# Will this change to a Trainium2 kernel pass its check?

The kernel runs 3 model parts in a row (unet, rnnt, qwen05) on the 8 cores of one Trainium2 chip. It is written with Tile and Bass and kept as a source tree under src/, which a build step joins into one file. The check builds it, runs it in the instruction-level simulator with the race detector on, and compares the outputs with a reference. The source before the change passes.

## The change

~~~diff
--- a/src/unet/attention.py
+++ b/src/unet/attention.py
@@ -1,20 +1,22 @@
 from src.common.matmul import accumulate
 from src.common.shapes import ACT, BF16, D, P
 from src.common.softmax import divided, exponents, turn
-from src.unet.config import HEADS, OWN, ROWS, RUNS, TILES
+from src.unet.config import OWN, ROWS, RUNS, TILES
 class Attention:
     def __init__(self, k, q, k_all, v_all, vec):
         self.k, self.q, self.k_all, self.v_all, self.vec = k, q, k_all, v_all, vec
         self.mix, self.p, self.tot, self.pt = k.sb("mix", [P, TILES, OWN], BF16), {}, {}, {}
-    def scores(self, h):
-        k, (j, half) = self.k, divmod(h, 2)
-        part = slice(half * D, half * D + D)
-        keys = self.k_all[part, :, j * OWN : (j + 1) * OWN].rearrange("p r (i s) -> p i r s", i=RUNS)
-        ps = k.ps("s_ps", [OWN, RUNS, 8, 16], h)
+    def scores(self, j):
+        k, keys = self.k, self.k_all[:, :, j * OWN : (j + 1) * OWN].rearrange("p r (i s) -> p i r s", i=RUNS)
+        ps = [k.ps("s_ps", [OWN, RUNS, 8, 16], half) for half in range(2)]
         for lo, hi in ((0, 4), (4, RUNS)):
-            k.nc.tensor.matmul(ps[:, lo:hi], lhsT=self.q[part, j, :], rhs=keys[:, lo:hi], start=True, stop=True)
-        self.p[h] = k.sb(f"p{h % 3}", [OWN, ROWS], BF16)
-        self.tot[h] = exponents(k, "u", ps[:].rearrange("q i r s -> q (i r s)"), self.p[h][:], h % 3)
+            for half in range(2):
+                part = slice(half * D, half * D + D)
+                k.nc.tensor.matmul(ps[half][:, lo:hi], lhsT=self.q[part, j, :], rhs=keys[part, lo:hi], start=True, stop=True)
+        for half in range(2):
+            h = 2 * j + half
+            self.p[h] = k.sb(f"p{h % 4}", [OWN, ROWS], BF16)
+            self.tot[h] = exponents(k, "u", ps[half][:].rearrange("q i r s -> q (i r s)"), self.p[h][:], h % 4)
     def turned(self, h):
         k = self.k
         k.nc.vector.reciprocal(out=self.tot[h][:], in_=self.tot[h][:])
@@ -35,12 +37,11 @@
             k.nc.tensor.transpose(ps[:], self.pair[:].rearrange("q a d -> q (a d)"), k.consts.ident[:OWN, :OWN])
             k.nc.scalar.activation(out=self.mix[:, j, :], in_=ps[:], func=ACT.Identity, bias=self.vec["b_v"][:, j : j + 1], scale=1.0)
     def run(self):
-        for step in range(HEADS + 2):
-            if step < HEADS:
-                self.scores(step)
-            if 1 <= step <= HEADS:
-                self.turned(step - 1)
-            if step >= 2:
-                self.mixed(step - 2)
+        for j in range(TILES + 1):
+            if j < TILES:
+                self.scores(j)
+            for h in (2 * j - 2, 2 * j - 1) if j else ():
+                self.turned(h)
+                self.mixed(h)
         return self.mix
 
--- a/src/unet/plan.py
+++ b/src/unet/plan.py
@@ -5,7 +5,7 @@
 LATE = [
     ("groups", 3840), ("gn_sums", 64), ("gn_own", 64), ("gn_all", 512), ("gn_tot", 64), ("gn_a", 32), ("gn_b", 32), ("gn_t", 32), ("cbias", 32),
     ("x2", 1920), ("h3", 960), ("k_own", 960), ("v_own", 1280), ("q_own", 960), ("k_all", 7680), ("v_all", 7680),
-    ("p0", 1536), ("p1", 1536), ("p2", 1536), ("pt0", 1152), ("pt1", 1152), ("u_max0", 32), ("u_sum0", 32), ("u_max1", 32), ("u_sum1", 32), ("u_max2", 32), ("u_sum2", 32), ("mix", 960), ("pair0", 256), ("pair1", 256), ("rows0", 1280),
+    ("p0", 1536), ("p1", 1536), ("p2", 1536), ("p3", 1536), ("pt0", 1152), ("pt1", 1152), ("u_max0", 32), ("u_sum0", 32), ("u_max1", 32), ("u_sum1", 32), ("u_max2", 32), ("u_sum2", 32), ("u_max3", 32), ("u_sum3", 32), ("mix", 960), ("pair0", 256), ("pair1", 256), ("rows0", 1280),
 ]
 PLAN = lay(SHARED[0] + sum(size for _, size in FIRST), SHARED[1], EARLY) | lay(*REST, LATE)
 PLAN["mask_f"], PLAN["trig_rows"] = PLAN["mix"], PLAN["q_own"]
~~~

## Review

The diff moves the unet attention from one head per step to one pair of heads per step. This read asks how turned and mixed in src/unet/attention.py use p, tot, pt, pair and the PSUM slots, since those hunks are only partly shown in the diff.

~~~text
$ cat -n src/unet/attention.py | sed -n '1,50p'
1	from src.common.matmul import accumulate
2	from src.common.shapes import ACT, BF16, D, P
3	from src.common.softmax import divided, exponents, turn
4	from src.unet.config import HEADS, OWN, ROWS, RUNS, TILES
5	class Attention:
6	    def __init__(self, k, q, k_all, v_all, vec):
7	        self.k, self.q, self.k_all, self.v_all, self.vec = k, q, k_all, v_all, vec
8	        self.mix, self.p, self.tot, self.pt = k.sb("mix", [P, TILES, OWN], BF16), {}, {}, {}
9	    def scores(self, h):
10	        k, (j, half) = self.k, divmod(h, 2)
11	        part = slice(half * D, half * D + D)
12	        keys = self.k_all[part, :, j * OWN : (j + 1) * OWN].rearrange("p r (i s) -> p i r s", i=RUNS)
13	        ps = k.ps("s_ps", [OWN, RUNS, 8, 16], h)
14	        for lo, hi in ((0, 4), (4, RUNS)):
15	            k.nc.tensor.matmul(ps[:, lo:hi], lhsT=self.q[part, j, :], rhs=keys[:, lo:hi], start=True, stop=True)
16	        self.p[h] = k.sb(f"p{h % 3}", [OWN, ROWS], BF16)
17	        self.tot[h] = exponents(k, "u", ps[:].rearrange("q i r s -> q (i r s)"), self.p[h][:], h % 3)
18	    def turned(self, h):
19	        k = self.k
20	        k.nc.vector.reciprocal(out=self.tot[h][:], in_=self.tot[h][:])
21	        self.pt[h] = k.sb(f"pt{h % 2}", [P, RUNS, OWN], BF16)
22	        turn(k, self.p.pop(h), RUNS, k.ps("pt_ps", [P, RUNS, OWN], h, dtype=BF16), self.pt[h],
23	             k.nc.vector.tensor_copy if h % 2 else k.nc.scalar.copy)
24	    def mixed(self, h):
25	        k, (j, half) = self.k, divmod(h, 2)
26	        ps = k.ps("mix_ps", [OWN, D])
27	        first = accumulate(k.nc, ps[:], ((self.pt[h][:, i, :], self.v_all[:, i, h * D : h * D + D]) for i in range(RUNS)))
28	        if h == 0:
29	            k.stream.window("values", first)
30	        if half == 0:
31	            self.pair = k.sb(f"pair{j % 2}", [OWN, 2, D], BF16)
32	        divided(k, self.pair[:, half, :], ps[:], self.tot.pop(h)[:])
33	        if half:
34	            ps = k.ps("pair_ps", [P, OWN], dtype=BF16)
35	            k.nc.tensor.transpose(ps[:], self.pair[:].rearrange("q a d -> q (a d)"), k.consts.ident[:OWN, :OWN])
36	            k.nc.scalar.activation(out=self.mix[:, j, :], in_=ps[:], func=ACT.Identity, bias=self.vec["b_v"][:, j : j + 1], scale=1.0)
37	    def run(self):
38	        for step in range(HEADS + 2):
39	            if step < HEADS:
40	                self.scores(step)
41	            if 1 <= step <= HEADS:
42	                self.turned(step - 1)
43	            if step >= 2:
44	                self.mixed(step - 2)
45	        return self.mix
~~~

Lines 9 to 45 show the old loop running scores, turned and mixed for three different heads, with p by h modulo 3 and PSUM index h. The diff also edits src/unet/plan.py. This read asks for the LATE sizes and what bound lay is given.

~~~text
$ cat -n src/unet/plan.py | sed -n '1,40p'
1	from src.common.arena import lay
2	from src.qwen.plan import REST, SHARED
3	from src.rnnt.plan import FIRST
4	EARLY = [("x_rows", 1280), ("h_c1", 1200), ("y1", 2160), ("h_c2", 1080), ("member", 1280), ("gn_sq", 384), ("xT", 1200)]
5	LATE = [
6	    ("groups", 3840), ("gn_sums", 64), ("gn_own", 64), ("gn_all", 512), ("gn_tot", 64), ("gn_a", 32), ("gn_b", 32), ("gn_t", 32), ("cbias", 32),
7	    ("x2", 1920), ("h3", 960), ("k_own", 960), ("v_own", 1280), ("q_own", 960), ("k_all", 7680), ("v_all", 7680),
8	    ("p0", 1536), ("p1", 1536), ("p2", 1536), ("pt0", 1152), ("pt1", 1152), ("u_max0", 32), ("u_sum0", 32), ("u_max1", 32), ("u_sum1", 32), ("u_max2", 32), ("u_sum2", 32), ("mix", 960), ("pair0", 256), ("pair1", 256), ("rows0", 1280),
9	]
10	PLAN = lay(SHARED[0] + sum(size for _, size in FIRST), SHARED[1], EARLY) | lay(*REST, LATE)
11	PLAN["mask_f"], PLAN["trig_rows"] = PLAN["mix"], PLAN["q_own"]
~~~

The attention lines printed before use the PSUM names s_ps, pt_ps, mix_ps and pair_ps, and the helpers exponents, turn and divided. This search asks where those names, lay, SHARED and REST, and the methods sb and ps are defined or placed in src/.

~~~text
$ grep -rnE 's_ps|pt_ps|mix_ps|pair_ps|def lay|SHARED|REST|def (sb|ps)\b|def (exponents|turn|divided)|Attention\(' src
src/qwen/layer.py:29:        attention = Attention(k, h, q, self.keys[l][: h + 1], self.values[l][: h + 1], self.tables)
src/qwen/project.py:9:    return column_sums(k, "rms_ps", sq, n)
src/qwen/plan.py:2:SHARED = ACTS[0], ACTS[0] + 14976
src/qwen/plan.py:3:REST = SHARED[1], ACTS[1]
src/qwen/plan.py:11:PLAN = lay(*SHARED, [(f"{name}{h}", 3584) for h in range(2) for name in ("part", "parts")]) | lay(*REST, ITEMS)
src/qwen/attention.py:21:        w, ps = h * EACH + i, k.ps("qs_ps", [ROWS, WINDOWS, CORES, RUN], GROUPS * i + g)
src/qwen/attention.py:29:    def turned(self, i, g):
src/qwen/attention.py:33:        turn(k, self.p.pop((i, g)), self.h * EACH + i + 1, k.ps("qpt_ps", [P, WINDOWS, ROWS], dtype=BF16), self.pt[i, g],
src/qwen/attention.py:37:        ps, pair = k.ps("qmix_ps", [ROWS, GROUPS, D]), k.sb(f"q_pair{self.h}", [ROWS, GROUPS, D], BF16)
src/banks.py:2:    "x_ps": (6,), "groups_ps": (0, 1, 2, 3), "vec_ps": (7,), "hc_ps": (6,), "trig_ps": (6,), "out_ps": (7,), "warm_ps": (5,),
src/banks.py:4:    "s_ps": (0, 2), "pt_ps": (4, 5), "mix_ps": (6,), "pair_ps": (7,), "o_ps": (0, 1, 2, 3),
src/banks.py:6:    "kv_ps": (5,), "rms_ps": (6, 5), "krot_ps": (6,), "q_ps": (7,), "qrot_ps": (6,),
src/banks.py:7:    "vt_ps": (6,), "qs_ps": (4, 5, 2, 3), "qpt_ps": (6,), "qmix_ps": (7,), "qback_ps": (7,), "qo_ps": (4,),
src/common/output.py:7:    def turn(self, y):
src/common/arena.py:6:def lay(start, end, items):
src/common/arena.py:15:    def sb(self, name, shape, dtype=F32, at=None):
src/common/arena.py:18:    def ps(self, name, shape, n=0, dtype=F32):
src/common/groupnorm.py:16:        ps = k.ps("groups_ps", [P, 3, P], j)
src/common/softmax.py:2:def exponents(k, name, scores, p, slot):
src/common/softmax.py:8:def turn(k, p, blocks, ps, out, copy):
src/common/softmax.py:13:def divided(k, out, mixed, tot):
src/common/kernel.py:8:    def sb(self, *args, **kw):
src/common/kernel.py:10:    def ps(self, *args, **kw):
src/rnnt/mlp.py:14:def layer_norm(k, x, vec):
src/rnnt/plan.py:2:from src.qwen.plan import SHARED
src/rnnt/plan.py:7:PLAN = lay(*SHARED, ITEMS)
src/unet/layer.py:33:        return finish(k, x2, Attention(k, q, k_all, v_all, vec).run(), vec)
src/unet/plan.py:2:from src.qwen.plan import REST, SHARED
src/unet/plan.py:10:PLAN = lay(SHARED[0] + sum(size for _, size in FIRST), SHARED[1], EARLY) | lay(*REST, LATE)
src/unet/attention.py:13:        ps = k.ps("s_ps", [OWN, RUNS, 8, 16], h)
src/unet/attention.py:18:    def turned(self, h):
src/unet/attention.py:22:        turn(k, self.p.pop(h), RUNS, k.ps("pt_ps", [P, RUNS, OWN], h, dtype=BF16), self.pt[h],
src/unet/attention.py:26:        ps = k.ps("mix_ps", [OWN, D])
src/unet/attention.py:34:            ps = k.ps("pair_ps", [P, OWN], dtype=BF16)
src/unet/resnet.py:9:def turned_rows(k, x_rows):
~~~

plan.py lines 5 to 11 place LATE by lay inside REST, and mask_f and trig_rows alias mix and q_own; those lines did not show whether the sizes fit. The search pointed to src/common/arena.py lines 6 to 18. This read asks how lay assigns offsets and what bound it checks.

~~~text
$ cat -n src/common/arena.py | sed -n '1,50p'
1	from src.common.shapes import F32, P, nbytes
2	RING = 0, 154368
3	KEEP = 154368, 158528
4	ACTS = 158528, 212480
5	BANK = 2048
6	def lay(start, end, items):
7	    out, at = {}, start
8	    for name, size in items:
9	        out[name], at = at, at + (size + 31) // 32 * 32
10	    assert at <= end, f"plan needs {at - end} bytes more"
11	    return out
12	class Arena:
13	    def __init__(self, sbuf, psum, plan, banks):
14	        self.sbuf, self.psum, self.plan, self.banks = sbuf, psum, plan, banks
15	    def sb(self, name, shape, dtype=F32, at=None):
16	        at = self.plan[name] if at is None else at
17	        return self.sbuf.tile(list(shape), dtype, name=name, tag=name, offset=at)
18	    def ps(self, name, shape, n=0, dtype=F32):
19	        cols, bank = 1, self.banks[name][n % len(self.banks[name])]
20	        for size in shape[1:]:
21	            cols *= size
22	        assert shape[0] <= P and bank * BANK + cols * nbytes(dtype) <= 8 * BANK, name
23	        return self.psum.tile(list(shape), dtype, name=name, tag=f"{name}{bank}", offset=bank * BANK)
~~~

The search pointed to src/common/softmax.py lines 2, 8 and 13 for exponents, turn and divided. This read asks which tiles exponents makes from name and slot, which engines write and read the totals, and what becomes of the tile that it returns.

~~~text
$ cat -n src/common/softmax.py | sed -n '1,30p'
1	from src.common.shapes import ACT, ALU, AX, F32
2	def exponents(k, name, scores, p, slot):
3	    nc, rows = k.nc, scores.shape[0]
4	    low, tot = (k.sb(f"{name}_{n}{slot}", [rows, 1], F32) for n in ("max", "sum"))
5	    nc.vector.tensor_reduce(out=low[:], in_=scores, axis=AX.X, op=ALU.max, negate=True)
6	    nc.scalar.activation(out=p, in_=scores, func=ACT.Exp, bias=low[:], scale=1.0, accum_out=tot[:])
7	    return tot
8	def turn(k, p, blocks, ps, out, copy):
9	    rows = p.shape[0]
10	    for b in range(blocks):
11	        k.nc.tensor.transpose(ps[:, b, :], p[:, b * 128 : b * 128 + 128], k.consts.ident[:rows, :rows])
12	    copy(out[:, :blocks, :], ps[:, :blocks, :])
13	def divided(k, out, mixed, tot):
14	    k.nc.vector.tensor_scalar(out=out, in0=mixed, scalar1=tot, scalar2=None, op0=ALU.mult)
~~~

The search showed in src/qwen/plan.py line 2 that SHARED spans 14976 from ACTS[0] and in line 3 that REST runs from SHARED[1] to ACTS[1]. This read asks what else lies in REST beside the LATE tiles.

~~~text
$ cat -n src/qwen/plan.py | sed -n '1,30p'
1	from src.common.arena import ACTS, lay
2	SHARED = ACTS[0], ACTS[0] + 14976
3	REST = SHARED[1], ACTS[1]
4	ITEMS = []
5	for h in range(2):
6	    ITEMS += [(f"{name}{h}", size) for name, size in (
7	        ("q_xa", 896), ("q_xb", 896), ("q_xg", 896), ("q_sq", 448), ("q_v", 128), ("q_y", 128), ("q_t", 128), ("q_h", 448),
8	        ("kv_t", 256), ("kv_b", 128), ("k_cos", 128), ("k_sin", 128), ("kv_send", 128), ("kv_all", 1024), ("v_keys", 512),
9	        ("q_q", 448), ("q_mix", 448), ("q_pair", 256), ("h_all", 3584), ("hid", 2560), ("qp", 1024), ("qpt", 896), ("qw_max0", 32), ("qw_sum0", 32), ("qw_max1", 32), ("qw_sum1", 32), ("gate", 1024), ("rows1", 1280))]
10	ITEMS += [("q_f", 896), ("q_b", 448), ("q_cos", 896), ("q_sin", 896)]
11	PLAN = lay(*SHARED, [(f"{name}{h}", 3584) for h in range(2) for name in ("part", "parts")]) | lay(*REST, ITEMS)
12	for h in range(2):
13	    PLAN[f"q_out{h}"] = PLAN[f"q_h{h}"]
14	    PLAN[f"rows2{h}"] = PLAN[f"h_all{h}"]
15	    PLAN[f"v_flat{h}"] = PLAN[f"q_xg{h}"]
16	    for g in range(2):
17	        PLAN[f"qp{h}0{g}"], PLAN[f"qp{h}1{g}"] = PLAN[f"qp{g}"], PLAN[f"hid{h}"] + 1024 * g
18	PLAN["last_rows"] = PLAN["q_xa0"]
~~~

No bound fails: REST is 212480-158528-14976=38976 and LATE sums to 35968, or 37568 with 1536+64 more. REST also holds q_f, q_b, q_cos and q_sin; two ITEMS blocks of 17920 put q_cos at 35840+896+448=37184, while rows0 would now end at 37568. Which code makes these tiles and mask_f, rows0, trig_rows?

~~~text
$ grep -rnE 'q_f|q_b"|q_cos|q_sin|rows0|mask_f|trig_rows|rows\{|at=|window|last_rows|Tables\(|tables' src
src/qwen/layer.py:11:        self.tables = load.Tables(k, pid)
src/qwen/layer.py:14:        self.tables.prepare(self.k)
src/qwen/layer.py:15:        self.vec = self.tables.vec
src/qwen/layer.py:24:        self.queries[h], self.every[h] = yield from project_half(self.k, l, h, self.x[h], self.vec, self.tables)
src/qwen/layer.py:28:        k.stream.window(f"keys{l}{h}", first)
src/qwen/layer.py:29:        attention = Attention(k, h, q, self.keys[l][: h + 1], self.values[l][: h + 1], self.tables)
src/qwen/feed.py:27:        k.stream.window(f"units{l}{h}_{m}", mm)
src/qwen/project.py:34:    f, lo, hi = k.sb("q_f", [P, PER, OWN], F32), slice(0, D), slice(D, P)
src/qwen/project.py:40:    f, b, q = pair_heads(k, ps, factor), k.sb("q_b", [P, PER, OWN], BF16), k.sb(f"q_q{h}", [P, EACH, PER, RUN], BF16)
src/qwen/project.py:43:    rotate(k, ("q_cos", "q_sin"), b[:], trig[:, 2:4], rot, rot_ps[:], q[:].rearrange("p i m s -> p m i s"),
src/qwen/project.py:46:def project_half(k, l, h, x, vec, tables):
src/qwen/project.py:54:    trig = tables.trig[:, :, h * OWN : (h + 1) * OWN]
src/qwen/project.py:55:    every = keys_values(k, l, h, kv_ps, factor, vec, trig, tables.rot)
src/qwen/project.py:60:    q = queries(k, l, h, q_ps, factor, vec, trig, tables.rot)
src/qwen/plan.py:10:ITEMS += [("q_f", 896), ("q_b", 448), ("q_cos", 896), ("q_sin", 896)]
src/qwen/plan.py:18:PLAN["last_rows"] = PLAN["q_xa0"]
src/qwen/attention.py:14:    def __init__(self, k, h, q, keys, values, tables):
src/qwen/attention.py:17:        self.spread, self.mask = tables.spread[:].rearrange("s m t -> s (m t)"), tables.mask[:].rearrange("s (r t) -> s r t", r=CORES)
src/qwen/load.py:21:def trig_rows(k, pid):
src/qwen/load.py:22:    rows = k.sb("trig_rows", [WINDOWS * RUN, 2, 4, 32], BF16)
src/qwen/load.py:25:    return batch(k, "trig_rows", rows, dmas, [k.nc.sync])
src/qwen/load.py:38:    dram, rows = k.nc.inline_tensor(table, name="qwen_mask"), k.sb("mask_f", [RUN, P], F32)
src/qwen/load.py:56:        self.vec_rows, self.trig_rows, self.mask_rows = vectors(k), trig_rows(k, pid), mask_rows(k, pid)
src/qwen/load.py:58:        self.vec, self.trig, self.rot = columns(k, "qwen_vec", self.vec_rows), trig(k, self.trig_rows), rotation(k)
src/schedule.py:10:from src.windows import WINDOWS
src/schedule.py:23:        y0, rows0 = unet.run()
src/schedule.py:26:        rows0.turn(y0)
src/schedule.py:27:        rows0.send()
src/schedule.py:48:    for rows in (rows0, *rnnt.rows, rows2):
src/common/output.py:6:        self.k, self.n, self.part, self.own, self.ch, self.name = k, n, part, own, ch, f"rows{n}{part}"
src/common/output.py:22:        every = self.k.sb("last_rows", [self.own, CORES, self.ch], BF16)
src/common/arena.py:15:    def sb(self, name, shape, dtype=F32, at=None):
src/common/stream.py:23:    def __init__(self, k, loads, windows):
src/common/stream.py:25:        self.loads, self.windows = {load.name: load for load in loads}, dict(windows)
src/common/stream.py:27:    def window(self, name, gate=None):
src/common/stream.py:28:        for load in self.windows.pop(name, "").split():
src/common/stream.py:32:        w = self.tiles[load.name] = k.sb("w_" + load.name, [P, load.tiles, load.n], BF16, at=PLACES[load.name])
src/common/exchange.py:4:    _send(k, dst, src, stream, sizes, repeat=pattern)
src/unet/layer.py:16:        k.stream.window("start")
src/unet/plan.py:8:    ("p0", 1536), ("p1", 1536), ("p2", 1536), ("pt0", 1152), ("pt1", 1152), ("u_max0", 32), ("u_sum0", 32), ("u_max1", 32), ("u_sum1", 32), ("u_max2", 32), ("u_sum2", 32), ("mix", 960), ("pair0", 256), ("pair1", 256), ("rows0", 1280),
(45 lines in all)
~~~

The grep shows q_f, q_b, q_cos and q_sin made in src/qwen/project.py, mask_f and trig_rows made in src/qwen/load.py lines 22 and 38, and rows0 turned and sent from src/schedule.py lines 23 to 27. In which program order do the unet, the tables, the rows0 send, and the qwen layers run?

~~~text
$ cat -n src/schedule.py | sed -n '1,60p'
1	from src.common.consts import Consts
2	from src.common.order import by_hand, through
3	from src.common.stream import Stream
4	from src.qwen.layer import Qwen
5	from src.qwen.load import loads as qwen_loads
6	from src.rnnt.layer import Rnnt
7	from src.rnnt.load import loads as rnnt_loads
8	from src.unet.layer import Unet
9	from src.unet.load import loads as unet_loads
10	from src.windows import WINDOWS
11	A, B = 0, 1
12	def run(k):
13	    pid = k.nc.partition_id()
14	    k.stream = Stream(k, unet_loads(k.ins) + rnnt_loads(k.ins) + qwen_loads(k.ins), WINDOWS)
15	    with by_hand(k):
16	        k.consts = Consts(k)
17	        unet, rnnt, qwen = Unet(k, pid), Rnnt(k, pid), Qwen(k, pid)
18	        unet.begin()
19	        unet.prepare()
20	        unet.first()
21	        rnnt.prepare()
22	        qwen.prepare()
23	        y0, rows0 = unet.run()
24	        rnnt.begin(y0)
25	        rnnt.steps(0, 2)
26	        rows0.turn(y0)
27	        rows0.send()
28	        through(rnnt.finish(A))
29	        qwen.begin(A, rnnt.y1[A])
30	        projections = qwen.project(0, A)
31	        next(projections), next(projections)
32	        rnnt.steps(2, 4)
33	        through(projections)
34	    through(qwen.attend(0, A))
35	    through(rnnt.finish(B))
36	    qwen.begin(B, rnnt.y1[B])
37	    through(qwen.side(0, B))
38	    through(qwen.feed(0, A))
39	    for rows in rnnt.rows:
40	        rows.send()
41	    through(qwen.side(1, A))
42	    through(qwen.feed(0, B))
43	    through(qwen.side(1, B))
44	    through(qwen.feed(1, A))
45	    rows2 = qwen.result(A)
46	    through(qwen.feed(1, B))
47	    rows2.send()
48	    for rows in (rows0, *rnnt.rows, rows2):
49	        rows.store(k.nc.sync, qwen.first["units11"])
50	    qwen.result(B).finish([k.nc.sync, k.nc.scalar])
~~~

The grep showed output rows named rows0 in src/common/output.py line 6 and a last_rows tile in line 22, but not how long rows0 stays live. This read asks what reads rows0 when it is sent.

~~~text
$ cat -n src/common/output.py | sed -n '1,40p'
1	from src.common.exchange import gather
2	from src.common.order import behind
3	from src.common.shapes import BF16, CORES, P, RUN
4	class Rows:
5	    def __init__(self, k, n, part, own, ch):
6	        self.k, self.n, self.part, self.own, self.ch, self.name = k, n, part, own, ch, f"rows{n}{part}"
7	    def turn(self, y):
8	        k, tiles = self.k, self.ch // P
9	        self.rows = k.sb(self.name, [self.own, self.ch], BF16)
10	        ps = k.ps("out_ps", [self.own, tiles, P], dtype=BF16)
11	        for t in range(tiles):
12	            k.nc.tensor.transpose(ps[:, t, :], y[:, t, :], k.consts.ident[:])
13	        k.nc.vector.tensor_copy(self.rows[:], ps[:].rearrange("p t c -> p (t c)"))
14	    def send(self):
15	        self.every = self.k.nc.dram_tensor(self.name, [self.own // RUN, CORES, RUN, self.ch], BF16)
16	        gather(self.k, self.every[:, :, :, :], self.rows[:], "R (i s) c -> S i R s c", stream=self.name, s=RUN)
17	    def store(self, engine, after=None):
18	        first = self.own * CORES * int(self.part or 0)
19	        out = self.k.outs[self.n][first : first + self.own * CORES, :].rearrange("(i r s) c -> i r s c", r=CORES, s=RUN)
20	        behind(self.k, engine.dma_start(out=out, in_=self.every[:, :, :, :]).ins, after)
21	    def finish(self, engines):
22	        every = self.k.sb("last_rows", [self.own, CORES, self.ch], BF16)
23	        gather(self.k, every[:], self.rows[:], "R p c -> S p R c", stream=self.name)
24	        out = self.k.outs[self.n][self.own * CORES * int(self.part or 0) :, :].rearrange("(i r s) c -> i s r c", r=CORES, s=RUN)
25	        for i in range(self.own // RUN):
26	            engines[i % len(engines)].dma_start(out=out[i], in_=every[i * RUN : (i + 1) * RUN])
~~~

schedule.py lines 22 to 33 put qwen.prepare before unet.run, and rows0.send in line 27 before qwen.project in line 30, all under by_hand; output.py lines 14 to 16 pass rows0 to gather, but do not show what ends its use. Does by_hand, imported from src/common/order.py, fix each engine to program order, and does it drop tile waits?

~~~text
$ cat -n src/common/order.py | sed -n '1,50p'
1	from contextlib import contextmanager
2	from concourse import mybir
3	SYNC = mybir.DependencyInfo(mybir.DependencyClass.Sync, mybir.DependencyReason.DATA)
4	QUEUE = mybir.DependencyInfo(mybir.DependencyClass.NoSync, mybir.DependencyReason.SCHED_ONLY)
5	def behind(k, ins, other):
6	    if other is not None:
7	        k.tc.add_manual_dep(ins, other.ins.name, SYNC, reason="held back")
8	def queued(k, ins, other):
9	    if other is not None and not k.by_hand:
10	        k.tc.add_manual_dep(ins, other.ins.name, QUEUE, reason="queued")
11	@contextmanager
12	def by_hand(k):
13	    e = mybir.EngineType
14	    with k.tc.manual_schedule(engines={e.PE, e.Activation, e.DVE, e.SP}):
15	        k.by_hand = True
16	        yield
17	        k.by_hand = False
18	def through(chain):
19	    for _ in chain:
20	        pass
~~~

output.py lines 14 to 16 and arena.py line 17 leave open what happens when tiles of different tags share bytes at explicit offsets, as mask_f and mix or rows0 and q_cos would. Which lines of docs/ say whether Tile orders a new tile behind the accesses of overlapping older tiles?

~~~text
$ grep -rnE '[Oo]verlap|offset=|row group|tile_position|released' docs
(library or docs, not printed)
~~~

order.py lines 12 to 16 put PE, Activation, DVE and SP under manual_schedule and show no dropped waits. The docs grep pointed to docs/trainium-docs/programming-models/02-tile.md lines 48 to 61 on tiles with offsets. Which earlier tiles does a first write wait for, and what happens on later use of an old tile?

~~~text
$ cat -n docs/trainium-docs/programming-models/02-tile.md | sed -n '44,120p'
(library or docs, not printed)
~~~

02-tile.md lines 48 and 62 to 63 answer for overlap: the first write of a tile placed with offset= waits for the last use of tiles written earlier on its bytes, and a single instruction that writes one tile while it reads a different one sharing those bytes is refused at the compile as a deadlock; manual_schedule is not explained in those lines. Not read: src/common/exchange.py, src/common/stream.py, src/qwen/project.py. Does the changed kernel pass the check?

## Verdict

1. The change issues scores for both heads of a pair, then turned and mixed for the previous pair; it adds p3, u_max3 and u_sum3.
2. Size: REST is 212480-158528-14976=38976; LATE is 35968+1536+64=37568, so the assert in arena.py line 10 holds.
3. Slots: scores(j) writes slots 2j and 2j+1 modulo 4, while the pending heads 2j-2 and 2j-1 hold the other two. The old modulo 3 kept three heads. softmax.py lines 4 to 7 give each slot its own max and sum; pt and pair are consumed by mixed in order.
4. PSUM: 768 fp32 columns are 3072 bytes, so s_ps takes banks 0-1 and 2-3 (banks.py line 4). The interleaved halves write different banks; pt_ps, mix_ps and pair_ps lie in 4 to 7.
5. Placement, the heaviest risk: rows0 moves from 34688-35968 to 36288-37568, onto q_f, q_b and q_cos; before, it shared 128 bytes with q_f. schedule.py lines 27 and 30 send it before projection, and 02-tile.md line 48 adds the wait. mask_f stays on mix, prepared before unet.run. Whether gather's read is seen by Tile is open, weighed as likely tracked.
6. Order: each use in attention follows its producer in call order. The gate of the values window, attention.py line 29, comes after one more scores; stream.py was not read, so this is open, likely only timing.

Forecast: passes.

## The check

~~~text
tile_stack_unet_rnnt_qwen05.py: 41 modules, 1220 lines
Relative error of output 0 in the simulator: 2.867e-03
Relative error of output 1 in the simulator: 3.722e-03
Relative error of output 2 in the simulator: 4.186e-03
1 passed
~~~

## What the pass rests on

The run answers that the changed kernel passes. The slot count rests on attention.py and softmax.py lines 4 to 7: exp of head 3 and the copy of pt for head 0 are both on the scalar engine, and divided for head 0 reads its sum. Does manual_schedule keep call order on each listed engine, per docs/?

~~~text
$ grep -rnE 'manual_schedule|Manual schedule|Deadlock detected|waiting for tile slot' docs/trainium-docs/programming-models/02-tile.md
(library or docs, not printed)
~~~

The diff sets slot h modulo 4 for both p and the call of exponents. This read asks for the exact lines of the changed src/unet/attention.py where the slot is chosen, and the call order of scores, turned and mixed that follows in run.

~~~text
$ cat -n src/unet/attention.py | sed -n '9,47p'
9	    def scores(self, j):
10	        k, keys = self.k, self.k_all[:, :, j * OWN : (j + 1) * OWN].rearrange("p r (i s) -> p i r s", i=RUNS)
11	        ps = [k.ps("s_ps", [OWN, RUNS, 8, 16], half) for half in range(2)]
12	        for lo, hi in ((0, 4), (4, RUNS)):
13	            for half in range(2):
14	                part = slice(half * D, half * D + D)
15	                k.nc.tensor.matmul(ps[half][:, lo:hi], lhsT=self.q[part, j, :], rhs=keys[part, lo:hi], start=True, stop=True)
16	        for half in range(2):
17	            h = 2 * j + half
18	            self.p[h] = k.sb(f"p{h % 4}", [OWN, ROWS], BF16)
19	            self.tot[h] = exponents(k, "u", ps[half][:].rearrange("q i r s -> q (i r s)"), self.p[h][:], h % 4)
20	    def turned(self, h):
21	        k = self.k
22	        k.nc.vector.reciprocal(out=self.tot[h][:], in_=self.tot[h][:])
23	        self.pt[h] = k.sb(f"pt{h % 2}", [P, RUNS, OWN], BF16)
24	        turn(k, self.p.pop(h), RUNS, k.ps("pt_ps", [P, RUNS, OWN], h, dtype=BF16), self.pt[h],
25	             k.nc.vector.tensor_copy if h % 2 else k.nc.scalar.copy)
26	    def mixed(self, h):
27	        k, (j, half) = self.k, divmod(h, 2)
28	        ps = k.ps("mix_ps", [OWN, D])
29	        first = accumulate(k.nc, ps[:], ((self.pt[h][:, i, :], self.v_all[:, i, h * D : h * D + D]) for i in range(RUNS)))
30	        if h == 0:
31	            k.stream.window("values", first)
32	        if half == 0:
33	            self.pair = k.sb(f"pair{j % 2}", [OWN, 2, D], BF16)
34	        divided(k, self.pair[:, half, :], ps[:], self.tot.pop(h)[:])
35	        if half:
36	            ps = k.ps("pair_ps", [P, OWN], dtype=BF16)
37	            k.nc.tensor.transpose(ps[:], self.pair[:].rearrange("q a d -> q (a d)"), k.consts.ident[:OWN, :OWN])
38	            k.nc.scalar.activation(out=self.mix[:, j, :], in_=ps[:], func=ACT.Identity, bias=self.vec["b_v"][:, j : j + 1], scale=1.0)
39	    def run(self):
40	        for j in range(TILES + 1):
41	            if j < TILES:
42	                self.scores(j)
43	            for h in (2 * j - 2, 2 * j - 1) if j else ():
44	                self.turned(h)
45	                self.mixed(h)
46	        return self.mix
~~~

02-tile.md lines 184 and 206 answer yes: inside the region each listed engine keeps its written order, and the compile stops with a deadlock if the slot for one instruction can be freed by nothing but a later instruction of the same engine. Lines 16 to 19 and 39 to 45 of attention.py show both scores before turned and mixed. What does the build do when the sums have three slots in place of four?

The fourth sum slot, chosen by h % 4 in attention.py line 19, keeps u_sum of head 0 apart from that of head 3. With three slots, exp of head 3 on the scalar engine must wait for divided of head 0, the last use of u_sum0. That needs the head 0 value matmuls, hence pt of head 0, copied by scalar.copy, which is written after exp of head 3 on the same engine. The manual order forbids moving the copy ahead, so the waits should form a cycle.

~~~diff
--- a/src/unet/attention.py
+++ b/src/unet/attention.py
@@ -16,7 +16,7 @@
         for half in range(2):
             h = 2 * j + half
             self.p[h] = k.sb(f"p{h % 4}", [OWN, ROWS], BF16)
-            self.tot[h] = exponents(k, "u", ps[half][:].rearrange("q i r s -> q (i r s)"), self.p[h][:], h % 4)
+            self.tot[h] = exponents(k, "u", ps[half][:].rearrange("q i r s -> q (i r s)"), self.p[h][:], h % 3)
     def turned(self, h):
         k = self.k
         k.nc.vector.reciprocal(out=self.tot[h][:], in_=self.tot[h][:])
~~~

Likely a deadlock at the build: Tile's scheduler should stop with a message about a tile slot, likely naming u_sum0, with the scalar engine's exp of head 3 (softmax.py line 6) among the stuck instructions.

~~~text
tile_stack_unet_rnnt_qwen05.py: 41 modules, 1220 lines
E   concourse.bass_interp.DeadlockException: Deadlock detected!
E   Tile kv_all0_1887 (needed by I-1889, InstRemoteDMABroadcastHostgenTriggerAnt from src/common/exchange.py:8) is waiting for a slot of tag 'kv_all0' (without tag= or offset=, a tile's tag is its name) of pool 'arena' (bufs=1); live tiles on the bytes of that tag's free slots: x2_575.
E   Tile kv_all1_2632 (needed by I-2634, InstRemoteDMABroadcastHostgenTriggerAnt from src/common/exchange.py:8) is waiting for a slot of tag 'kv_all1' (without tag= or offset=, a tile's tag is its name) of pool 'arena' (bufs=1); live tiles on the bytes of that tag's free slots: v_all_774.
E   Tile w_qwen_gate1_3425 (needed by I-4467, InstRemoteWaitInc from src/common/stream.py:35) is waiting for a slot of tag 'w_qwen_gate1' (without tag= or offset=, a tile's tag is its name) of pool 'arena' (bufs=1); live tiles on the bytes of that tag's free slots: w_rnnt_in_930.
E   Tile h_all0_2391 (needed by I-2393, InstRemoteDMABroadcastHostgenTriggerAnt from src/common/exchange.py:8) is waiting for a slot of tag 'h_all0' (without tag= or offset=, a tile's tag is its name) of pool 'arena' (bufs=1); live tiles on the bytes of that tag's free slots: k_all_772, q_own_844.
E   Tile u_sum0_910 (needed by I-912, InstActivation from src/common/softmax.py:6) is waiting for a slot of tag 'u_sum0' (without tag= or offset=, a tile's tag is its name) of pool 'arena' (bufs=1); all of that tag's slots are held by u_sum0_889.
E   If the tiles on a line above must be live at the same time, raise bufs= for their tag or give some of them another tag.
E   If tiles on the same bytes must be live at the same time, give one of them other bytes, for example with offset= or a larger ring window.
Core 0 deadlocked waiting for tile slot kv_all0_1887 (space=SB, bytes=131072, tag=Some("kv_all0_arena_95")) in I-1889
Core 0 deadlocked waiting for tile slot kv_all1_2632 (space=SB, bytes=131072, tag=Some("kv_all1_arena_95")) in I-2634
Core 0 deadlocked waiting for tile slot w_qwen_gate1_3425 (space=SB, bytes=1089536, tag=Some("w_qwen_gate1_arena_95")) in I-4467
Core 0 deadlocked waiting for tile slot h_all0_2391 (space=SB, bytes=458752, tag=Some("h_all0_arena_95")) in I-2393
Core 0 deadlocked waiting for tile slot u_sum0_910 (space=SB, bytes=4096, tag=Some("u_sum0_arena_95")) in I-912
(cores stuck: [0]; every core's waits and its program are in check.log)
1 failed
~~~

## Why

In src/unet/attention.py, scores for heads 2 and 3 are now written before turned and mixed for head 0. The fourth slot, u_sum3, lets exp of head 3 write its sum while divided of head 0 still needs u_sum0. With h % 3 for exponents, the build deadlocked: the activation at softmax.py line 6 waited for the u_sum0 slot, held by an earlier u_sum0 tile. Divided of head 0 depends on a scalar.copy written after that exp on the same engine, Activation, which order.py line 14 puts under manual_schedule. u_max also went to three slots, but the message names u_sum0. The runs do not isolate p3, interleaved matmuls or moved rows0.

In both passing versions, divided was written before the exp that reused its sum slot; where that exp preceded the scalar.copy divided needed, the build failed.

Read before the verdict: src/unet/attention.py:1-50, src/unet/plan.py:1-40, src/common/arena.py:1-50, src/common/softmax.py:1-30, src/qwen/plan.py:1-30, src/schedule.py:1-60, src/common/output.py:1-40, src/common/order.py:1-50, docs/trainium-docs/programming-models/02-tile.md:44-120.
